# Will this change to a Trainium2 kernel pass its check?

The kernel runs 3 model parts in a row (beit, dsv2, gptneo) on the 8 cores of one Trainium2 chip. It is written with Tile and Bass and kept as a source tree under src/, which a build step joins into one file. The check builds it, runs it in the instruction-level simulator with the race detector on, and compares the outputs with a reference. The source before the change passes.

## The change

~~~diff
--- a/src/dsv2/config.py
+++ b/src/dsv2/config.py
@@ -1,4 +1,5 @@
 SCALE = 0.093819419
 HID_TILES = [128] * 6 + [112]
 SPLIT = 384
+HALVES = slice(0, 192), slice(192, 384)
 
--- a/src/dsv2/experts.py
+++ b/src/dsv2/experts.py
@@ -2,17 +2,17 @@
 from src.common.norms import inv_root
 from src.common.order import NUMBER
 from src.common.sems import RING
-from src.dsv2.config import HID_TILES
+from src.dsv2.config import HALVES, HID_TILES
 ALU = mybir.AluOpType
 ACT = mybir.ActivationFunctionType
-def half(nc, arena, t, s, w, name, bank, j, m):
+def half(nc, arena, t, s, w, name, bank, j, m, tokens=slice(0, 384)):
     n = HID_TILES[j]
     for part in {0: (f"w{name}0",), 3: (f"w{name}1",), 5: (f"s{name}1",)}.get(j, ()) if m == 0 else ():
         load = NUMBER["dsv2." + part]
         nc.tensor.wait_ge(s.ring[load % RING], 16 * (load // RING + 1))
     for r in range(8):
-        mm = nc.tensor.matmul(arena.bank(bank, 384, rows=n), w[:, 2 * r + m, j * 128:j * 128 + n], (t.xg0, t.xg1)[m][:, r, :],
-                              start=m == 0 and r == 0, stop=m == 1 and r == 7)
+        mm = nc.tensor.matmul(arena.bank(bank, 384, rows=n)[:, tokens], w[:, 2 * r + m, j * 128:j * 128 + n], (t.xg0, t.xg1)[m][:, r, tokens],
+                              start=m == 0 and r == 0 and tokens.start == 0, stop=m == 1 and r == 7)
     return mm
 def inverse_root(nc, arena, c, t, s):
     ss = arena.bank(4, 384)
@@ -23,9 +23,10 @@
     for i in range(2):
         nc.vector.tensor_tensor(t.rstg[:, i, :], t.rst[:], t.gates[:, i, :], ALU.mult).then_inc(s.dve, 1)
 def up(nc, arena, c, t, s):
-    for j in range(2):
-        half(nc, arena, t, s, t.wg, "g", j, j, 0)
-        half(nc, arena, t, s, t.wu, "u", 2 + j, j, 0)
+    for tokens in HALVES:
+        for j in range(2):
+            half(nc, arena, t, s, t.wg, "g", j, j, 0, tokens)
+            half(nc, arena, t, s, t.wu, "u", 2 + j, j, 0, tokens)
     for j, n in enumerate(HID_TILES):
         b = j % 2
         if j >= 2:
--- a/src/dsv2/out_proj.py
+++ b/src/dsv2/out_proj.py
@@ -2,31 +2,48 @@
 from src.common.consts import first_column
 from src.common.order import NUMBER
 from src.common.sems import RING
+from src.dsv2.config import HALVES
 ALU = mybir.AluOpType
 def run(nc, arena, c, t, s):
     g = first_column("dsv2_g_m")
     ss = arena.bank(2, 384)
     load = NUMBER["dsv2.wo"]
     nc.tensor.wait_ge(s.ring[load % RING], 16 * (load // RING + 1))
-    for h, mix in enumerate((t.mix0, t.mix1)):
-        for m in range(2):
-            for r in range(8):
-                mm = nc.tensor.matmul(arena.bank(m, 384), t.wo[:, 2 * r + h, m * 128:(m + 1) * 128], mix[:, r, :],
-                                      start=h == 0 and r == 0, stop=h == 1 and r == 7)
-            if h or m == 0:
-                mm.then_inc(s.pe, 1)
-    for m, xgs in enumerate((t.xgs0, t.xgs1)):
-        y = arena.bank(m, 384)
-        nc.vector.wait_ge(s.pe, m + 2)
-        nc.vector.scalar_tensor_tensor(xgs[:], y, c.cols_b[:, g + m:g + m + 1], t.residg[:, m, :], ALU.mult, ALU.add).then_inc(s.dve, 1)
-        nc.vector.tensor_tensor(t.x2T[:, m, :].rearrange("p (r c) -> p r c", r=6), y.rearrange("p (r c) -> p r c", r=6),
-                                t.resid[:, 2:8, m, :], ALU.add).then_inc(s.dve, 1)
-        nc.vector.wait_ge(s.dve, 3 * m + 2)
+    every = slice(0, 384)
+    banks = {HALVES[0].stop: 0, HALVES[1].stop: 4}
+    def where(m, tokens):
+        return arena.bank(1 if m else banks[tokens.stop], tokens.stop - tokens.start)
+    def contract(h, m, tokens):
+        for r in range(8):
+            mm = nc.tensor.matmul(where(m, tokens), t.wo[:, 2 * r + h, m * 128:(m + 1) * 128], (t.mix0, t.mix1)[h][:, r, tokens],
+                                  start=h == 0 and r == 0, stop=h == 1 and r == 7)
+        return mm
+    def gained(out, m, tokens):
+        nc.vector.scalar_tensor_tensor(out[:], where(m, tokens), c.cols_b[:, g + m:g + m + 1],
+                                       t.residg[:, m, tokens], ALU.mult, ALU.add).then_inc(s.dve, 1)
+    def squares(m, parts, dve):
+        for tokens in parts:
+            cores = slice(tokens.start // 64, tokens.stop // 64)
+            last = nc.vector.tensor_tensor(t.x2T[:, m, tokens].rearrange("p (r c) -> p r c", c=64),
+                                           where(m, tokens).rearrange("p (r c) -> p r c", c=64), t.resid[:, 2:8, m, :][:, cores, :], ALU.add)
+        last.then_inc(s.dve, 1)
+        nc.vector.wait_ge(s.dve, dve + 1)
         nc.vector.tensor_tensor(t.sq[:, m, :], t.x2T[:, m, :], t.x2T[:, m, :], ALU.mult).then_inc(s.dve, 1)
+    for m, tokens in ((0, HALVES[0]), (0, HALVES[1]), (1, every)):
+        contract(0, m, tokens)
+    for i, tokens in enumerate(HALVES):
+        contract(1, 0, tokens).then_inc(s.pe, 1)
+        nc.vector.wait_ge(s.pe, i + 1)
+        gained((t.xgs0, t.xgs1)[i], 0, tokens)
+    contract(1, 1, every).then_inc(s.pe, 1)
+    squares(0, HALVES, 2)
+    nc.vector.wait_ge(s.pe, 3)
+    gained(t.xgs2, 1, every)
+    squares(1, (every,), 5)
     for m in range(2):
-        nc.tensor.wait_ge(s.dve, 3 * m + 3)
+        nc.tensor.wait_ge(s.dve, 3 * m + 4)
         nc.tensor.matmul(ss, c.ones[:], t.sq[:, m, :], start=m == 0, stop=m == 1).then_inc(s.pe, 1)
     nc.scalar.wait_ge(s.pe, 5)
     nc.scalar.copy(t.ssrow[:], ss[0:1, :]).then_inc(s.act, 1)
-    return 5, 1, 6, 0
+    return 5, 1, 7, 0
 
--- a/src/dsv2/plan.py
+++ b/src/dsv2/plan.py
@@ -41,8 +41,9 @@
     "dsv2.mixs1": ("act", 5888, [128, 384], BF16),
     "dsv2.x2T": ("raw", 24576, [128, 2, 384], F32),
     "dsv2.residg": ("act", 6656, [128, 2, 384], BF16),
-    "dsv2.xgs0": ("early", 35328, [128, 384], BF16),
-    "dsv2.xgs1": ("early", 36096, [128, 384], BF16),
+    "dsv2.xgs0": ("early", 35328, [128, 192], BF16),
+    "dsv2.xgs1": ("early", 35712, [128, 192], BF16),
+    "dsv2.xgs2": ("early", 36096, [128, 384], BF16),
     "dsv2.sq": ("early", 36864, [128, 2, 384], BF16),
     "dsv2.ssrow": ("early", 38400, [1, 384], F32),
     "dsv2.x2n": ("act", 5376, [128, 3, 256], F32),
--- a/src/dsv2/stages.py
+++ b/src/dsv2/stages.py
@@ -4,6 +4,7 @@
 from src.common.sems import settle
 from src.common.warm import warm
 from src.dsv2 import attention as mix
+from src.dsv2.config import HALVES
 from src.dsv2.start import landing
 from src.dsv2 import down as out_sums, experts as hidden, finish as total, latents, lift, out_proj, query
 from src.gptneo import stages as gptneo
@@ -41,17 +42,18 @@
         gptneo.keys(k, 0)
 def experts(k):
     nc, tc, arena, c, s, t = k.nc, k.tc, k.arena, k.c, k.s, k.d
-    with tc.collective(replica_groups=EVERY, shared_outs=[x[:] for x in (t.xg0, t.xg1, t.ssall)], sems=3) as cc:
+    with tc.collective(replica_groups=EVERY, shared_outs=[x[:] for x in (t.xg0, t.xg1, t.ssall)], sems=4) as cc:
         done = {}
         with tc.tile_critical(name="dsv2_out", done=done):
             warm(nc, arena, c, 3, 3)
             at = out_proj.run(nc, arena, c, t, s)
-            done.update({(s.dve, 1): [t.xgs0[:]], (s.dve, 4): [t.xgs1[:]], (s.dve, 5): [t.x2T[:]]})
+            done.update({(s.dve, 1): [t.xgs0[:]], (s.dve, 2): [t.xgs1[:]], (s.dve, 5): [t.xgs2[:]], (s.dve, 6): [t.x2T[:]]})
             settle(done, s, at, [t.wo, t.mix0, t.mix1, t.resid, t.residg, t.x2T, t.sq, t.ssrow, c.ones, c.eye, c.cols_b,
-                                 *[arena.banks[i] for i in (0, 1, 2, 3)]])
-        gather(cc, 0, t.xg0[:], t.xgs0[:])
-        gather(cc, 1, t.xg1[:], t.xgs1[:])
-        gather(cc, 2, t.ssall[:], t.ssrow[:], "R p c -> S (R p) c")
+                                 *[arena.banks[i] for i in (0, 1, 2, 3, 4)]])
+        for i, tokens in enumerate(HALVES):
+            gather(cc, i, t.xg0[:, :, tokens], (t.xgs0, t.xgs1)[i][:])
+        gather(cc, 2, t.xg1[:], t.xgs2[:])
+        gather(cc, 3, t.ssall[:], t.ssrow[:], "R p c -> S (R p) c")
     done = {}
     with tc.tile_critical(name="dsv2_x2rows", done=done):
         at = total.residual_rows(nc, arena, c, t, s)
~~~

## Review

The change splits dsv2 expert gathers and moves banks and semaphore counts. How does src/dsv2/experts.py wait on its inputs and place its banks before the change?

~~~text
$ cat -n src/dsv2/experts.py | sed -n '1,80p'
1	from concourse import mybir
2	from src.common.norms import inv_root
3	from src.common.order import NUMBER
4	from src.common.sems import RING
5	from src.dsv2.config import HID_TILES
6	ALU = mybir.AluOpType
7	ACT = mybir.ActivationFunctionType
8	def half(nc, arena, t, s, w, name, bank, j, m):
9	    n = HID_TILES[j]
10	    for part in {0: (f"w{name}0",), 3: (f"w{name}1",), 5: (f"s{name}1",)}.get(j, ()) if m == 0 else ():
11	        load = NUMBER["dsv2." + part]
12	        nc.tensor.wait_ge(s.ring[load % RING], 16 * (load // RING + 1))
13	    for r in range(8):
14	        mm = nc.tensor.matmul(arena.bank(bank, 384, rows=n), w[:, 2 * r + m, j * 128:j * 128 + n], (t.xg0, t.xg1)[m][:, r, :],
15	                              start=m == 0 and r == 0, stop=m == 1 and r == 7)
16	    return mm
17	def inverse_root(nc, arena, c, t, s):
18	    ss = arena.bank(4, 384)
19	    nc.tensor.matmul(ss, c.ones32[0:8, :], t.ssall[:], start=True, stop=True).then_inc(s.pe, 1)
20	    nc.scalar.wait_ge(s.pe, 3)
21	    inv_root(nc, s, 0, t.rst[:], ss, c.eps6[:], 1.0 / 2048)
22	    nc.vector.wait_ge(s.act, 2)
23	    for i in range(2):
24	        nc.vector.tensor_tensor(t.rstg[:, i, :], t.rst[:], t.gates[:, i, :], ALU.mult).then_inc(s.dve, 1)
25	def up(nc, arena, c, t, s):
26	    for j in range(2):
27	        half(nc, arena, t, s, t.wg, "g", j, j, 0)
28	        half(nc, arena, t, s, t.wu, "u", 2 + j, j, 0)
29	    for j, n in enumerate(HID_TILES):
30	        b = j % 2
31	        if j >= 2:
32	            nc.tensor.wait_ge(s.dve, 3 * (j - 2) + 3)
33	            half(nc, arena, t, s, t.wg, "g", b, j, 0)
34	        half(nc, arena, t, s, t.wg, "g", b, j, 1).then_inc(s.pe, 1)
35	        if j >= 2:
36	            nc.tensor.wait_ge(s.dve, 3 * (j - 2) + 4)
37	            half(nc, arena, t, s, t.wu, "u", 2 + b, j, 0)
38	        half(nc, arena, t, s, t.wu, "u", 2 + b, j, 1).then_inc(s.pe, 1)
39	        if j == 0:
40	            inverse_root(nc, arena, c, t, s)
41	        of_gate, of_up = (1, 2) if j == 0 else (2 * j + 2, 2 * j + 3)
42	        t1, t2, sil = t.t1[0:n, b, :], t.t2[0:n, b, :], t.sil[0:n, b, :]
43	        scale = t.rst[0:n, :] if j == 6 else t.rstg[0:n, 1 if j == 5 else 0, :]
44	        nc.vector.wait_ge(s.pe, of_gate)
45	        if j == 0:
46	            nc.vector.wait_ge(s.dve, 2)
47	        nc.vector.tensor_tensor(t1, arena.bank(b, 384, rows=n), t.rst[0:n, :], ALU.mult).then_inc(s.dve, 1)
48	        nc.scalar.wait_ge(s.dve, 3 * j + 3)
49	        nc.scalar.activation(sil, t1, ACT.Silu).then_inc(s.act, 1)
50	        nc.vector.wait_ge(s.pe, of_up)
51	        nc.vector.tensor_tensor(t2, arena.bank(2 + b, 384, rows=n), scale, ALU.mult).then_inc(s.dve, 1)
52	        nc.vector.wait_ge(s.act, j + 3)
53	        nc.vector.wait_ge(s.dve, 3 * j + 4)
54	        nc.vector.tensor_tensor(t.hid[0:n, j, :], t2, sil, ALU.mult).then_inc(s.dve, 1)
55	    return 15, 9, 23, 0
~~~

The lines show experts.up filling banks 0 to 3 with a start flag at line 15, and line 18 using bank 4 for the sum. How does src/dsv2/stages.py wrap out_proj and experts, and what does it settle?

~~~text
$ cat -n src/dsv2/stages.py | sed -n '1,80p'
1	from contextlib import contextmanager
2	from src.beit import stages as beit
3	from src.common.exchange import EVERY, credit, gather, hold, scatter
4	from src.common.sems import settle
5	from src.common.warm import warm
6	from src.dsv2 import attention as mix
7	from src.dsv2.start import landing
8	from src.dsv2 import down as out_sums, experts as hidden, finish as total, latents, lift, out_proj, query
9	from src.gptneo import stages as gptneo
10	def attention(k):
11	    nc, tc, arena, c, s, t, b = k.nc, k.tc, k.arena, k.c, k.s, k.d, k.b
12	    hT = landing(k)
13	    with tc.collective(replica_groups=EVERY, shared_outs=[x[:] for x in (t.resid, t.lat, t.mix0, t.mix1)], sems=4) as cc:
14	        scatter(cc, 2, beit.flat(t.resid), b.y0T[:].rearrange("p d (s k) c -> p (d s) (k c)", k=2))
15	        done = {}
16	        with tc.tile_critical(name="dsv2_entry", done=done):
17	            nc.sync.wait_ge(s.pe, 3)
18	            k.load(done, "gptneo.k0", "dsv2.wu0")
19	            at = latents.norm(nc, arena, c, t, s)
20	            query.piece(nc, arena, t, 0)
21	            query.piece(nc, arena, t, 1)
22	            at = latents.turn(nc, arena, c, t, s, at)
23	            done[(s.dve, at[2])] = [t.lsrc[:], arena.banks[0][:], arena.banks[5][:]]
24	            query.piece(nc, arena, t, 2)
25	            at = query.roots(nc, arena, c, t, s, at)
26	            done[(s.dve, at[2])] = [arena.banks[3][:]]
27	            at = query.last_piece(nc, arena, t, s, at)
28	            settle(done, s, at, [t.wqc, t.latn, t.ktmp, t.krot, t.kcs, t.small, *hT, t.rall, t.rq, t.qn, t.qr, t.qtab,
29	                                 c.eye, c.ones32, c.cols_b, c.eps6, *[arena.banks[i] for i in (1, 2, 4, 7)]])
30	        gather(cc, 3, beit.flat(t.lat), t.lsrc[:].rearrange("p k c -> p (k c)"))
31	        beit.rows(k)
32	        done = {}
33	        with tc.tile_critical(name="dsv2_mix", done=done):
34	            at = lift.run(nc, arena, c, t, s)
35	            at, first = mix.run(nc, arena, c, t, s, at)
36	            done[(s.act, first)] = [t.mixs0[:]]
37	            settle(done, s, at, [t.lat, t.latv, t.lift, t.kn, t.v, t.qn, t.qr, t.p, t.pt, t.small, t.mixs1, t.resid, t.residg,
38	                                 c.eye, c.mask, c.cols_b, *arena.banks[0:7]])
39	        for h, (dst, src) in enumerate(((t.mix0, t.mixs0), (t.mix1, t.mixs1))):
40	            gather(cc, h, dst[:], src[:])
41	        gptneo.keys(k, 0)
42	def experts(k):
43	    nc, tc, arena, c, s, t = k.nc, k.tc, k.arena, k.c, k.s, k.d
44	    with tc.collective(replica_groups=EVERY, shared_outs=[x[:] for x in (t.xg0, t.xg1, t.ssall)], sems=3) as cc:
45	        done = {}
46	        with tc.tile_critical(name="dsv2_out", done=done):
47	            warm(nc, arena, c, 3, 3)
48	            at = out_proj.run(nc, arena, c, t, s)
49	            done.update({(s.dve, 1): [t.xgs0[:]], (s.dve, 4): [t.xgs1[:]], (s.dve, 5): [t.x2T[:]]})
50	            settle(done, s, at, [t.wo, t.mix0, t.mix1, t.resid, t.residg, t.x2T, t.sq, t.ssrow, c.ones, c.eye, c.cols_b,
51	                                 *[arena.banks[i] for i in (0, 1, 2, 3)]])
52	        gather(cc, 0, t.xg0[:], t.xgs0[:])
53	        gather(cc, 1, t.xg1[:], t.xgs1[:])
54	        gather(cc, 2, t.ssall[:], t.ssrow[:], "R p c -> S (R p) c")
55	    done = {}
56	    with tc.tile_critical(name="dsv2_x2rows", done=done):
57	        at = total.residual_rows(nc, arena, c, t, s)
58	        settle(done, s, at, [t.x2T, t.x2n, c.eye32, arena.banks[5], arena.banks[6]])
59	    gptneo.keys(k, 1)
60	    done = {}
61	    with tc.tile_critical(name="dsv2_up", done=done):
62	        nc.sync.wait_ge(s.pe, 1)
63	        k.load(done, "dsv2.wg1", "gptneo.wo")
64	        warm(nc, arena, c, 7, 3)
65	        at = hidden.up(nc, arena, c, t, s)
66	        settle(done, s, at, [t.xg0, t.xg1, t.wg, t.wu, t.ssall, t.rst, t.rstg, t.gates, t.t1, t.t2, t.sil, t.hid, c.ones, c.eye, c.ones32,
67	                             c.eps6, *[arena.banks[i] for i in (0, 1, 2, 3, 4, 7)]])
68	@contextmanager
69	def sums(k):
70	    t, g = k.d, k.g
71	    land = [t.yall0, t.yall1, t.y16all, t.y1all0, t.y1all1, t.y1all2, g.oall]
72	    with k.tc.collective(replica_groups=EVERY, shared_outs=[x[:] for x in land], sems=9) as cc:
73	        yield cc
74	def last_tokens(k, cc):
75	    nc, arena, s, t = k.nc, k.arena, k.s, k.d
76	    done = {}
77	    with k.tc.tile_critical(name="dsv2_last", done=done):
78	        at = out_sums.last_tokens(nc, arena, t, s, k.pid)
79	        done[(s.pe, 1)] = [t.hid[:], t.wd[:]]
80	        settle(done, s, at, [t.x2T, t.y16s, arena.banks[4]])
~~~

How does src/dsv2/out_proj.py, before the change, order the matmuls, the vector writes and the counts it returns?

~~~text
$ cat -n src/dsv2/out_proj.py | sed -n '1,40p'
1	from concourse import mybir
2	from src.common.consts import first_column
3	from src.common.order import NUMBER
4	from src.common.sems import RING
5	ALU = mybir.AluOpType
6	def run(nc, arena, c, t, s):
7	    g = first_column("dsv2_g_m")
8	    ss = arena.bank(2, 384)
9	    load = NUMBER["dsv2.wo"]
10	    nc.tensor.wait_ge(s.ring[load % RING], 16 * (load // RING + 1))
11	    for h, mix in enumerate((t.mix0, t.mix1)):
12	        for m in range(2):
13	            for r in range(8):
14	                mm = nc.tensor.matmul(arena.bank(m, 384), t.wo[:, 2 * r + h, m * 128:(m + 1) * 128], mix[:, r, :],
15	                                      start=h == 0 and r == 0, stop=h == 1 and r == 7)
16	            if h or m == 0:
17	                mm.then_inc(s.pe, 1)
18	    for m, xgs in enumerate((t.xgs0, t.xgs1)):
19	        y = arena.bank(m, 384)
20	        nc.vector.wait_ge(s.pe, m + 2)
21	        nc.vector.scalar_tensor_tensor(xgs[:], y, c.cols_b[:, g + m:g + m + 1], t.residg[:, m, :], ALU.mult, ALU.add).then_inc(s.dve, 1)
22	        nc.vector.tensor_tensor(t.x2T[:, m, :].rearrange("p (r c) -> p r c", r=6), y.rearrange("p (r c) -> p r c", r=6),
23	                                t.resid[:, 2:8, m, :], ALU.add).then_inc(s.dve, 1)
24	        nc.vector.wait_ge(s.dve, 3 * m + 2)
25	        nc.vector.tensor_tensor(t.sq[:, m, :], t.x2T[:, m, :], t.x2T[:, m, :], ALU.mult).then_inc(s.dve, 1)
26	    for m in range(2):
27	        nc.tensor.wait_ge(s.dve, 3 * m + 3)
28	        nc.tensor.matmul(ss, c.ones[:], t.sq[:, m, :], start=m == 0, stop=m == 1).then_inc(s.pe, 1)
29	    nc.scalar.wait_ge(s.pe, 5)
30	    nc.scalar.copy(t.ssrow[:], ss[0:1, :]).then_inc(s.act, 1)
31	    return 5, 1, 6, 0
~~~

The out_proj lines give the old counts 5, 1 and 6, and stages lines 49 to 54 give the releases and three gathers. The stages lines call settle and fill done with semaphore counts. How does src/common/sems.py turn those entries into releases?

~~~text
$ cat -n src/common/sems.py | sed -n '1,70p'
1	RING = 24
2	class Sems:
3	    def __init__(self, tc):
4	        self.pe, self.act, self.dve, self.pool, self.sp = (tc.alloc_semaphore(n) for n in ("pe", "act", "dve", "pool", "sp"))
5	        self.rows = tc.alloc_semaphore("rows")
6	        self.first = tc.alloc_semaphore("first")
7	        self.cols_a, self.cols_b = tc.alloc_semaphore("cols_a"), tc.alloc_semaphore("cols_b")
8	        self.ring = [tc.alloc_semaphore(f"ring{i}") for i in range(RING)]
9	def settle(done, s, at, tensors):
10	    for sem, value in zip((s.pe, s.act, s.dve, s.pool), at):
11	        if value:
12	            done.setdefault((sem, value), []).extend(x[:] for x in tensors)
~~~

The change narrows xgs0 and xgs1 and adds xgs2 in src/dsv2/plan.py. Which tiles share their bytes, and is there room in that area for each of the three?

~~~text
$ cat -n src/dsv2/plan.py | sed -n '1,80p'
1	from src.common.arena import BF16, F32
2	TABLE = {
3	    "dsv2.wqr": ("raw", 0, [128, 16, 384], BF16),
4	    "dsv2.wkvr": ("raw", 12288, [128, 16, 576], BF16),
5	    "dsv2.wqc": ("attn", 0, [128, 8, 512], BF16),
6	    "dsv2.lift": ("attn", 17408, [128, 4, 512], BF16),
7	    "dsv2.wo": ("attn", 21504, [128, 16, 256], BF16),
8	    "dsv2.wg": ("gate", 0, [128, 16, 880], BF16),
9	    "dsv2.wu": ("up", 0, [128, 16, 880], BF16),
10	    "dsv2.wd": ("down", 0, [128, 7, 2048], BF16),
11	    "dsv2.diag": ("act", 2048, [128, 16, 128], BF16),
12	    "dsv2.qtab": ("const", 3200, [128, 384], F32),
13	    "dsv2.cs": ("const", 4736, [128, 3, 128], BF16),
14	    "dsv2.kcs": ("const", 5504, [64, 128], BF16),
15	    "dsv2.cst": ("const", 7936, [128, 2, 96], BF16),
16	    "dsv2.grow": ("const", 8960, [1, 384], BF16),
17	    "dsv2.gates": ("const", 5760, [128, 2, 384], BF16),
18	    "dsv2.lsrc": ("const", 7296, [128, 5, 64], BF16),
19	    "dsv2.latn": ("const", 7936, [64, 512], BF16),
20	    "dsv2.krot": ("const", 8960, [64, 2, 64], BF16),
21	    "dsv2.ktmp": ("const", 9216, [64, 2, 64], F32),
22	    "dsv2.small": ("const", 9728, [128, 64], F32),
23	    "dsv2.hT0": ("attn", 8192, [128, 8, 2, 64], BF16),
24	    "dsv2.hT1": ("attn", 10240, [128, 8, 2, 64], BF16),
25	    "dsv2.hT2": ("attn", 12288, [128, 8, 2, 64], BF16),
26	    "dsv2.hT3": ("attn", 14336, [128, 8, 2, 64], BF16),
27	    "dsv2.rall": ("act", 0, [1, 8, 64], F32),
28	    "dsv2.rq": ("act", 2048, [128, 384], F32),
29	    "dsv2.lat": ("early", 8192, [128, 8, 5, 64], BF16),
30	    "dsv2.mix0": ("early", 13312, [128, 8, 384], BF16),
31	    "dsv2.mix1": ("early", 19456, [128, 8, 384], BF16),
32	    "dsv2.resid": ("early", 25600, [128, 8, 2, 64], BF16),
33	    "dsv2.qn": ("early", 27648, [128, 2, 384], BF16),
34	    "dsv2.qr": ("early", 29184, [128, 2, 384], BF16),
35	    "dsv2.kn": ("early", 30720, [128, 2, 384], BF16),
36	    "dsv2.v": ("early", 32256, [128, 3, 256], BF16),
37	    "dsv2.pt": ("early", 33792, [128, 2, 3, 384], BF16),
38	    "dsv2.p": ("early", 38400, [128, 3, 384], BF16),
39	    "dsv2.latv": ("act", 2048, [128, 4, 384], BF16),
40	    "dsv2.mixs0": ("act", 5120, [128, 384], BF16),
41	    "dsv2.mixs1": ("act", 5888, [128, 384], BF16),
42	    "dsv2.x2T": ("raw", 24576, [128, 2, 384], F32),
43	    "dsv2.residg": ("act", 6656, [128, 2, 384], BF16),
44	    "dsv2.xgs0": ("early", 35328, [128, 384], BF16),
45	    "dsv2.xgs1": ("early", 36096, [128, 384], BF16),
46	    "dsv2.sq": ("early", 36864, [128, 2, 384], BF16),
47	    "dsv2.ssrow": ("early", 38400, [1, 384], F32),
48	    "dsv2.x2n": ("act", 5376, [128, 3, 256], F32),
49	    "dsv2.xg0": ("early", 0, [128, 8, 384], BF16),
50	    "dsv2.xg1": ("early", 6144, [128, 8, 384], BF16),
51	    "dsv2.ssall": ("early", 40960, [8, 384], F32),
52	    "dsv2.rst": ("early", 27648, [128, 384], F32),
53	    "dsv2.rstg": ("early", 29184, [128, 2, 384], F32),
54	    "dsv2.t1": ("early", 32256, [128, 2, 384], F32),
55	    "dsv2.t2": ("early", 35328, [128, 2, 384], F32),
56	    "dsv2.sil": ("early", 38400, [128, 2, 384], BF16),
57	    "dsv2.hid": ("act", 0, [128, 7, 384], BF16),
58	    "dsv2.ysrc0": ("early", 13312, [128, 2048], BF16),
59	    "dsv2.ysrc1": ("early", 17408, [128, 2048], BF16),
60	    "dsv2.ysrc2": ("early", 21504, [128, 2048], BF16),
61	    "dsv2.yall0": ("gate", 0, [128, 8, 256], BF16),
62	    "dsv2.yall1": ("gate", 4096, [128, 8, 256], BF16),
63	    "dsv2.y16all": ("gate", 12288, [128, 8, 256], BF16),
64	    "dsv2.y1all0": ("up", 0, [128, 8, 256], BF16),
65	    "dsv2.y1all1": ("up", 4096, [128, 8, 256], BF16),
66	    "dsv2.y1all2": ("up", 8192, [128, 8, 256], BF16),
67	    "dsv2.four": ("up", 12288, [128, 4, 256], F32),
68	    "dsv2.y16s": ("gate", 22016, [128, 16, 16], BF16),
69	    "dsv2.y1n0": ("gate", 25088, [128, 256], BF16),
70	    "dsv2.y1n1": ("gate", 25600, [128, 256], BF16),
71	    "dsv2.y1n2": ("gate", 26112, [128, 256], BF16),
72	}
~~~

The plan lines put xgs0 at 35328 with 768 bytes before the change; after it xgs0 takes 384 bytes to 35712 and xgs1 384 bytes to 36096, where xgs2 starts. Dsv2.t2 at 35328 lies over them. How does src/common/arena.py hand out tiles and banks?

~~~text
$ cat -n src/common/arena.py | sed -n '1,36p'
1	from concourse import mybir
2	BF16, F32 = mybir.dt.bfloat16, mybir.dt.float32
3	P = 128
4	BASE, END = 16640, 229344
5	REGIONS = {
6	    "const": (0, 10752),
7	    "gate": (10752, 28160),
8	    "up": (38912, 28160),
9	    "down": (67072, 28672),
10	    "attn": (95744, 29696),
11	    "raw": (125440, 30720),
12	    "early": (156160, 42496),
13	    "act": (198656, 13984),
14	}
15	assert all(a + n <= END - BASE for a, n in REGIONS.values())
16	class Arena:
17	    def __init__(self, nc):
18	        self.nc = nc
19	        slab = nc.alloc_sbuf_tensor("arena", [P, END - BASE - 64], mybir.dt.uint8)
20	        assert slab is not None
21	        self.banks = [nc.alloc_psum_tensor(f"bank{i}", [P, 512], F32) for i in range(8)]
22	    def place(self, name, region, at, shape, dtype=BF16):
23	        first, room = REGIONS[region]
24	        size = (2 if dtype == BF16 else 4)
25	        for n in shape[1:]:
26	            size *= n
27	        assert at % 32 == 0 and at + size <= room, f"{name}: {at} + {size} bytes in {region} of {room}"
28	        return self.nc.alloc_sbuf_tensor_at(name, list(shape), dtype, offset=BASE + first + at)
29	    def bank(self, i, cols=512, rows=P):
30	        return self.banks[i][0:rows, 0:cols]
31	    def bank16(self, i):
32	        return self.banks[i][:, :].bitcast(BF16)
33	class Names:
34	    def __init__(self, arena, table):
35	        for name, (region, at, shape, dtype) in table.items():
36	            setattr(self, name.split(".")[1], arena.place(name, region, at, shape, dtype))
~~~

The stages lines place gptneo.keys between dsv2_x2rows and dsv2_up and before dsv2_out. Which banks and tiles do the stages of src/gptneo/stages.py take, bank 4 in particular?

~~~text
$ cat -n src/gptneo/stages.py | sed -n '1,57p'
1	from src.common.exchange import gather
2	from src.common.sems import settle
3	from src.gptneo import attention as mix
4	from src.gptneo import norm, out_proj, qkv, weights
5	def keys(k, h):
6	    nc, arena, c, s, t = k.nc, k.arena, k.c, k.s, k.g
7	    done = {}
8	    with k.tc.tile_critical(name=f"gptneo_keys{h}", done=done):
9	        at = weights.turn_keys(nc, arena, c, t, s, h)
10	        settle(done, s, at, [t.kp, c.eye, arena.banks[5], arena.banks[6]])
11	def arrived(k):
12	    nc, s, t, done = k.nc, k.s, k.g, {}
13	    with k.tc.tile_critical(name="gptneo_x", done=done):
14	        nc.scalar.preload_act_table_set("natural_log_exp_and_others")
15	        at = norm.gathered(nc, k.arena, k.c, t, k.d, s)
16	        settle(done, s, at, [k.d.y16all, t.xT, t.sums, k.c.eye, k.arena.banks[4]])
17	def centred(k):
18	    s, t, done = k.s, k.g, {}
19	    with k.tc.tile_critical(name="gptneo_centre", done=done):
20	        at = norm.centre(k.nc, k.arena, k.c, t, s)
21	        settle(done, s, at, [t.xT, t.sums, t.cen, t.sq, k.c.ones32, k.c.cols_b, k.arena.banks[5]])
22	def scaled(k):
23	    s, t, done = k.s, k.g, {}
24	    with k.tc.tile_critical(name="gptneo_scale", done=done):
25	        at = norm.scale(k.nc, k.arena, k.c, t, s)
26	        settle(done, s, at, [t.sums, t.cen, t.hT, k.c.ones32, k.c.cols_b, k.c.eps5, k.arena.banks[6]])
27	def projections(k):
28	    nc, tc, arena, s, t = k.nc, k.tc, k.arena, k.s, k.g
29	    done = {}
30	    with tc.tile_critical(name="gptneo_qkv", done=done):
31	        at = qkv.run(nc, arena, t, s)
32	        settle(done, s, at, [t.wq, t.wk, t.wv, t.hT, t.qf, t.qb, t.prod, t.vn, *[arena.banks[i] for i in (4, 5, 6)]])
33	def probabilities(k):
34	    nc, tc, arena, c, s, t = k.nc, k.tc, k.arena, k.c, k.s, k.g
35	    done = {}
36	    with tc.tile_critical(name="gptneo_p", done=done):
37	        at = mix.scores(nc, arena, c, t, s, (0, 0, 0, 0))
38	        at = mix.softmax(nc, arena, c, t, s, at)
39	        settle(done, s, at, [t.qb, t.prod, t.kp, t.sT, t.small, t.p, t.diag, c.eye32, c.ones32, *[arena.banks[i] for i in (4, 6, 7)]])
40	def attention(k, cc):
41	    nc, tc, arena, c, s, t = k.nc, k.tc, k.arena, k.c, k.s, k.g
42	    done = {}
43	    with tc.tile_critical(name="gptneo_mix", done=done):
44	        at = mix.mix(nc, arena, c, t, s)
45	        at = out_proj.share(nc, arena, t, s, at)
46	        done[(s.dve, at[2])] = [t.os[:]]
47	        at = out_proj.base(nc, arena, c, t, s, at)
48	        settle(done, s, at, [t.vn, t.vp, t.p, t.diag, t.pT, t.mix, t.wo, t.xT, t.xb, c.cols_a, c.eye, c.ones32,
49	                             *[arena.banks[i] for i in (4, 5, 7)]])
50	    gather(cc, 7, t.oall[:], t.os[:].rearrange("p t j -> p (t j)"))
51	def output(k):
52	    nc, arena, s, t = k.nc, k.arena, k.s, k.g
53	    done = {}
54	    with k.tc.tile_critical(name="gptneo_out", done=done):
55	        at = out_proj.run(nc, arena, k.c, t, s)
56	        settle(done, s, at, [t.oall, t.xb, t.o, k.c.eye, k.c.eye32, arena.banks[6]])
57	    k.out(k.outs[2][:, :].flatten().rearrange("(b p f) -> p b f", b=2, p=128), t.o[:])
~~~

The change makes the second half of a bank accumulate with start false after a start on the first half. Which pages of docs state what the start flag clears in a PSUM bank?

~~~text
$ grep -rnE 'pending|zero.region|accumulate_flag|start=True|start flag|matmul_start' docs
(library or docs, not printed)
~~~

The PSUM page, docs/trainium-docs/memories/02-psum.md, says start clears written bits over a whole bank for the quadrants touched, so the second half's first write would overwrite. Lines 153 to 175 describe the group check. Does it accept a second half that opens with start false?

~~~text
$ cat -n docs/trainium-docs/memories/02-psum.md | sed -n '153,175p'
(library or docs, not printed)
~~~

By the PSUM lines, a matmul without skip_group_check=True may have start false inside an open group where all the bits it meets are clear, and is refused with start false where no group is open. Which pages of docs explain done and same-engine ordering?

~~~text
$ grep -rnE 'tile_critical|same.engine|in.order.*(complete|retire)|prefix' docs
(library or docs, not printed)
~~~

The grep pointed to docs/trainium-docs/programming-models/02-tile.md. What do a section's entry waits and done mean there?

~~~text
$ cat -n docs/trainium-docs/programming-models/02-tile.md | sed -n '76,155p'
(library or docs, not printed)
~~~

Does the vector engine finish its instructions in order, so that an increment on a later one covers an earlier one, by the docs?

~~~text
$ grep -rnE '(complete|finish|retire)s? in (program |issue )?order|in-order (completion|retire)|(earlier|previous|preceding) (ones|instructions?|ops?) (on|of) (the|that) (same )?engine|covers every earlier|then_inc.*(earlier|order)' docs
(library or docs, not printed)
~~~

The docs confirm matmul order and FIFO vector queues. Vector completion order and the simulator's own group-check code stay open. Does the changed kernel pass with these left?

## Verdict

1. The change cuts token columns at 192 in out_proj and in the first matmuls of up, and sends xg0 in two gathers.
2. Memory: xgs0 takes 35328 to 35712, xgs1 to 36096, where xgs2 starts; 768 bytes, as before. Tile orders placed aliases such as pt and t2 at section edges.
3. Counts: PE gives 1, 2, 3, then 4, 5 for the sum. DVE gives 1, 2 (xgs0, xgs1), 3 (x2T), 4 (sq), 5 (xgs2), 6 (x2T), 7 (sq). The waits 3, 6 on DVE and 4, 7 on PE match, and the return is 5, 1, 7.
4. Banks: the halves use banks 0 and 4, each with its own start. Bank 4 is now settled; dsv2_x2rows and gptneo keys use 5 and 6.
5. In up, start on the first half clears the written bits of the whole bank; the second half overwrites, inside the group that stays open until m=1. By docs 02-psum.md this is accepted; the simulator's code was not seen.
6. Open: x2T's first half carries no increment, so it rests on vector order (docs: FIFO queue), likely sound. It does not weigh enough against a pass.

Forecast: passes.

## The check

~~~text
tile_stack_beit_dsv2_gptneo.py: 46 modules, 1731 lines
Relative error of output 0 in the simulator: 3.510e-03
Relative error of output 1 in the simulator: 5.895e-03
Relative error of output 2 in the simulator: 6.507e-03
1 passed
~~~

## What the pass rests on

The changed kernel passed, with relative errors of 3.510e-03, 5.895e-03 and 6.507e-03. The two halves in experts.up share one bank and the condition tokens.start == 0 lets the first half alone raise start. What does the check report when that condition is taken away?

In half of src/dsv2/experts.py the condition tokens.start == 0 keeps the second token half from raising start in a bank where the first half's group is still open. By 02-psum.md, start clears the written bits of the whole bank, so the m=1 matmuls would overwrite the first half's partial sums instead of adding to them. The page also says that the simulator refuses a start while a group is open in the same bank and quadrants, unless the matmul has skip_group_check=True, which half does not pass. The kernel should stop on that refusal in dsv2_up.

~~~diff
--- a/src/dsv2/experts.py
+++ b/src/dsv2/experts.py
@@ -12,7 +12,7 @@
         nc.tensor.wait_ge(s.ring[load % RING], 16 * (load // RING + 1))
     for r in range(8):
         mm = nc.tensor.matmul(arena.bank(bank, 384, rows=n)[:, tokens], w[:, 2 * r + m, j * 128:j * 128 + n], (t.xg0, t.xg1)[m][:, r, tokens],
-                              start=m == 0 and r == 0 and tokens.start == 0, stop=m == 1 and r == 7)
+                              start=m == 0 and r == 0, stop=m == 1 and r == 7)
     return mm
 def inverse_root(nc, arena, c, t, s):
     ss = arena.bank(4, 384)
~~~

The build likely succeeds and the simulator likely raises its group check at the second half's first matmul on bank 0 in dsv2_up, as a start comes while a group is open; likely no race is reported.

~~~text
tile_stack_beit_dsv2_gptneo.py: 46 modules, 1731 lines
E   concourse.bass_interp.WorkerFailure: Worker process crashed during simulation: 1 (exit code 1), 2 (exit code 1), 3 (exit code 1), 4 (exit code 1), 5 (exit code 1), 6 (exit code 1), 7 (exit code 1), 8 (exit code 1)
E   Worker 1 raised RuntimeError: I-1821: start=True matmul into bank0 clears the has_written bits of its PSUM bank on partitions 0-127 while an accumulation group is still open there (no stop=True yet): that group's next start=False matmul would overwrite its partial sums instead of accumulating
E   caused by RuntimeError: in instruction I-1821: OpDebugInfo(OpDebugInfoData { op_name: None, tensorizer_id: None, filename: Some("tile_stack_beit_dsv2_gptneo.py"), lineno: Some(950), bass_funcname: Some("dsv2_experts__half"), kernel_name: Some("test_tile_stack_beit_dsv2_gptneo:timed_kernel"), 
E   (The other workers' errors are in this exception's `raised`, and on stderr.)
1 failed
~~~

## Why

In half of src/dsv2/experts.py, the condition tokens.start == 0 lets the first token half of up open the group in each of banks 0 to 3, and the second half joins that open group with start false. The changed kernel passed. With only the condition taken away, all eight workers crashed, and worker 1 named a start=True matmul into bank0, issued from half, while a group was still open there. The runs do not isolate the other parts: the split of out_proj over banks 0 and 4, its DVE counts up to 7, the tiles xgs0, xgs1 and xgs2, and the split gather of xg0. In these runs, the versions with one start per accumulation group held, and the version that raised a second start inside an open group failed.

Read before the verdict: src/dsv2/experts.py:1-80, src/dsv2/stages.py:1-80, src/dsv2/out_proj.py:1-40, src/common/sems.py:1-70, src/dsv2/plan.py:1-80, src/common/arena.py:1-36, src/gptneo/stages.py:1-57, docs/trainium-docs/memories/02-psum.md:153-175, docs/trainium-docs/programming-models/02-tile.md:76-155.
